# Will this change to a Trainium2 kernel pass its check?

The kernel runs 3 model parts in a row (glmedge, zamba, falcon3) on the 8 cores of one Trainium2 chip. It is written with Tile and Bass and kept as a source tree under src/, which a build step joins into one file. The check builds it, runs it in the instruction-level simulator with the race detector on, and compares the outputs with a reference. The source before the change passes.

## The change

~~~diff
--- a/src/common/arena.py
+++ b/src/common/arena.py
@@ -1,10 +1,9 @@
 from concourse import mybir
 from src.common.types import BF, F32, P
-KB = 1024
 BASE, SIZE = 16512, 212_800
 class Arena:
     def __init__(self, nc, stack):
-        self.nc, self.tensors, self.spans = nc, {}, {}
+        self.nc, self.tensors = nc, {}
         left = nc._sbuf_addr_for_side("left")
         stack.enter_context(nc.sbuf_tensor("arena", [P, BASE - left + SIZE], mybir.dt.uint8))
         self.banks = [nc.alloc_psum_tensor(f"bank{i}", [P, 512], F32) for i in range(8)]
@@ -14,7 +13,6 @@
             size *= n
         assert offset % 32 == 0 and offset + size <= SIZE, (name, offset, size)
         assert name not in self.tensors, name
-        self.spans[name] = (offset, offset + size)
         self.tensors[name] = self.nc.alloc_sbuf_tensor_at(name, list(shape), dtype, offset=BASE + offset)
         return self.tensors[name]
     def __getitem__(self, name):
--- a/src/order1.py
+++ b/src/order1.py
@@ -66,12 +66,12 @@
         do(ffn.gate, 1, 0)
         do(ffn.up, 1, 0)
         do(ffn.turn, 0, 0)
+        do(ffn.gate, 0, 1)
+        do(ffn.turn, 1, 0)
+        do(ffn.up, 0, 1)
         do(ffn.stats, 2)
         do(ffn.gate, 2, 0)
         do(ffn.up, 2, 0)
-        do(ffn.turn, 1, 0)
-        do(ffn.gate, 0, 1)
-        do(ffn.up, 0, 1)
         do(ffn.gate, 1, 1, ffn.turn, 0, 1)
         do(down.product, 0, 0, 1, 2, 3)
     x.scatter(t("recv0")[:, :, 0:256], t("part0")[:, :, 0:256])
--- a/src/order2.py
+++ b/src/order2.py
@@ -20,7 +20,7 @@
         do(steps.widths, 0)
         do(taps.weigh, 0)
     x.gather(t("x1g1")[:], t("pay1")[:])
-    issue("loads5", [k.stream.hold("pay1"), k.stream.hold("part0"), *load2.out(k), *load3.constants(k), *load3.products(k), *load3.out(k)])
+    issue("loads5", [k.stream.hold("pay1"), k.stream.hold("part0"), *load2.out(k), *load3.keys(k, 0), *load3.keys(k, 1), *load3.constants(k), *load3.products(k), *load3.out(k)])
     with section(k, "first") as do:
         do(inproj.gate, 0)
         do(steps.sums, 0)
@@ -42,7 +42,6 @@
         do(scan.mix, 0, 0)
         do(down.pack, 2)
     x.gather(t("x1g2")[:], t("pay2")[:])
-    issue("loads6", [*load3.keys(k, 0), *load3.keys(k, 1)])
     with section(k, "ssm0") as do:
         do(gate.combine, 0)
         do(steps.sums, 1)
@@ -58,6 +57,8 @@
     with section(k, "hand") as do:
         do(scan.fades, 1, 0)
         do(scan.links, 1, 0)
+        do(keys.keys, 0)
+        do(keys.keys, 1)
         do(inproj.stats, 2)
         do(inproj.narrow, 2)
         do(inproj.values, 2)
@@ -70,12 +71,11 @@
         do(hand.hand)
         do(setup3.zeros)
     x.gather(t("h3g")[:], t("pay3")[:])
-    issue("loads7", load3.values(k))
+    issue("loads7", [*load3.keys(k, 2), *load3.keys(k, 3), *load3.values(k)])
     with section(k, "products3") as do:
         do(scan.mix, 1, 0)
         do(scan.fades, 1, 1)
         do(scan.links, 1, 1)
-        do(keys.keys, 0)
         do(scan.mix, 1, 1)
         do(gate.combine, 1)
         do(taps.columns, 2)
@@ -86,11 +86,9 @@
         do(steps.skipped, 2)
         do(gate.turn, 1)
         do(qkv3.products)
-        do(keys.keys, 1)
         do(qkv3.fold)
     x.to_pair(t("q3g")[:], t("q3s")[:])
     x.to_root((k.y[1][0], t("res30")[:]))
-    issue("loads8", [*load3.keys(k, 2), *load3.keys(k, 3)])
     with section(k, "scan2") as do:
         do(scan.mix, 2, 0)
         do(scan.fades, 2, 1)
~~~

## Review

The change moves ffn calls in src/order1.py, moves the key loads and keys.keys calls in src/order2.py, and drops KB and spans from Arena. First question: which lines of src/ still use spans or KB, the names that the change removes?

~~~text
$ grep -rnE 'spans|\bKB\b' src
src/common/arena.py:3:KB = 1024
src/common/arena.py:7:        self.nc, self.tensors, self.spans = nc, {}, {}
src/common/arena.py:17:        self.spans[name] = (offset, offset + size)
src/common/lanes.py:21:        self.k, self.used, self.ends, self.spans, self.marks = k, {}, {}, {}, {}
src/common/lanes.py:31:            span = self.spans.setdefault(name, {})
src/common/lanes.py:36:        span = self.spans.get(name) or {i: lane.count for i, lane in enumerate(self.k.lanes) if lane.count}
~~~

The grep answers that KB occurs on arena.py line 3 alone and that Arena.spans has no reader; the spans in lanes.py belong to another object. Next question: which files exist in src/, so that the homes of keys, ffn, load3 and the section helper can be found?

~~~text
$ wc -l src/*
    1 src/NAME
  206 src/build.py
   47 src/common/arena.py
   39 src/common/consts.py
   23 src/common/ctx.py
   55 src/common/exchange.py
   51 src/common/lanes.py
    2 src/common/loads.py
   15 src/common/norms.py
   31 src/common/partial.py
   19 src/common/payload.py
   15 src/common/plan.py
   35 src/common/stream.py
    8 src/common/types.py
    5 src/common/warm.py
   77 src/falcon3/attend.py
    7 src/falcon3/config.py
   17 src/falcon3/hand.py
   18 src/falcon3/keys.py
   18 src/falcon3/load.py
   20 src/falcon3/out.py
   42 src/falcon3/plan.py
   60 src/falcon3/qkv.py
   20 src/falcon3/setup.py
   59 src/glmedge/attend.py
    9 src/glmedge/config.py
   20 src/glmedge/down.py
   21 src/glmedge/enter.py
   43 src/glmedge/ffn.py
   29 src/glmedge/load.py
   54 src/glmedge/plan.py
   19 src/glmedge/project.py
   54 src/glmedge/qkv.py
   34 src/main.py
   95 src/order1.py
  133 src/order2.py
   36 src/schedule.py
    9 src/zamba/config.py
   47 src/zamba/gate.py
   39 src/zamba/inproj.py
   22 src/zamba/load.py
   39 src/zamba/plan.py
   45 src/zamba/scan.py
   10 src/zamba/setup.py
   64 src/zamba/steps.py
   51 src/zamba/taps.py
 1763 total
~~~

This read asks how the second order file sequences the loads, sections and transfers around the moved keys.keys calls.

~~~text
$ cat -n src/order2.py | sed -n '1,80p'
1	from src.common import warm
2	from src.common.lanes import section
3	from src.falcon3 import attend as attend3
4	from src.falcon3 import hand, keys
5	from src.falcon3 import load as load3
6	from src.falcon3 import out as out3
7	from src.falcon3 import qkv as qkv3
8	from src.falcon3 import setup as setup3
9	from src.glmedge import down, ffn
10	from src.zamba import gate, inproj, scan, steps, taps
11	from src.zamba import load as load2
12	def layer2(k):
13	    t, x, issue = k.t, k.exchange, k.stream.issue
14	    with section(k, "products") as do:
15	        do(inproj.stats, 0)
16	        do(inproj.narrow, 0)
17	        do(down.leave, 1)
18	        do(inproj.values, 0)
19	        do(down.pack, 1)
20	        do(steps.widths, 0)
21	        do(taps.weigh, 0)
22	    x.gather(t("x1g1")[:], t("pay1")[:])
23	    issue("loads5", [k.stream.hold("pay1"), k.stream.hold("part0"), *load2.out(k), *load3.constants(k), *load3.products(k), *load3.out(k)])
24	    with section(k, "first") as do:
25	        do(inproj.gate, 0)
26	        do(steps.sums, 0)
27	        do(warm.warm, 8)
28	        do(taps.shift, 0)
29	        do(inproj.stats, 1)
30	        do(inproj.narrow, 1)
31	        do(taps.columns, 0)
32	        do(steps.rows, 0)
33	        do(steps.scaled, 0)
34	        do(steps.skipped, 0)
35	        do(inproj.values, 1)
36	        do(steps.widths, 1)
37	        do(scan.fades, 0, 0)
38	        do(scan.links, 0, 0)
39	        do(down.leave, 2)
40	        do(taps.weigh, 1)
41	        do(inproj.gate, 1)
42	        do(scan.mix, 0, 0)
43	        do(down.pack, 2)
44	    x.gather(t("x1g2")[:], t("pay2")[:])
45	    issue("loads6", [*load3.keys(k, 0), *load3.keys(k, 1)])
46	    with section(k, "ssm0") as do:
47	        do(gate.combine, 0)
48	        do(steps.sums, 1)
49	        do(taps.shift, 1)
50	        do(gate.turn, 0)
51	        do(taps.columns, 1)
52	        do(steps.rows, 1)
53	        do(steps.scaled, 1)
54	        do(steps.skipped, 1)
55	        do(gate.out, 0, 0, 1, 2, 3)
56	    x.to_root(*((k.y[0][b], t(f"res2{b}")[:]) for b in range(3)))
57	    x.scatter(t("recv0")[:], t("part0")[:])
58	    with section(k, "hand") as do:
59	        do(scan.fades, 1, 0)
60	        do(scan.links, 1, 0)
61	        do(inproj.stats, 2)
62	        do(inproj.narrow, 2)
63	        do(inproj.values, 2)
64	        do(steps.widths, 2)
65	        do(taps.weigh, 2)
66	        do(inproj.gate, 2)
67	        do(steps.sums, 2)
68	        do(taps.shift, 2)
69	        do(gate.leave, 0)
70	        do(hand.hand)
71	        do(setup3.zeros)
72	    x.gather(t("h3g")[:], t("pay3")[:])
73	    issue("loads7", load3.values(k))
74	    with section(k, "products3") as do:
75	        do(scan.mix, 1, 0)
76	        do(scan.fades, 1, 1)
77	        do(scan.links, 1, 1)
78	        do(keys.keys, 0)
79	        do(scan.mix, 1, 1)
80	        do(gate.combine, 1)
~~~

The prior lines showed the old order up to keys.keys 0 on line 78. This read asks which tiles keys.keys reads and writes, and on which engines.

~~~text
$ cat -n src/falcon3/keys.py | sed -n '1,18p'
1	from src.common.types import P
2	def keys(k, piece):
3	    kc, kT, marks = k.t(f"kc{piece % 2}"), k.t(f"kT{piece // 2}"), []
4	    for pair in range(2):
5	        bank = k.tr.hold(k.pe)
6	        for b in range(2):
7	            for e in range(2):
8	                for j in range(2):
9	                    at = ((b * 2 + e) * 2 + j) * P
10	                    flip = k.pe.transpose(bank.bf[:, at : at + P], kc[:, 2 * pair + b, j, e * P : (e + 1) * P], k.t("ident")[:])
11	        full = k.pe.tick(flip)
12	        lane, copy = ((k.dve, k.dve.tensor_copy), (k.act, k.act.copy))[pair]
13	        at = piece % 2 * 4 + 2 * pair
14	        lane.wait(full)
15	        marks.append(lane.tick(copy(kT[:, at : at + 2, :, :], bank.bf.rearrange("p (b e s) -> p b e s", b=2, e=2))))
16	        bank.free(marks[-1])
17	    k.now.post(f"kT{piece}", *marks)
18	    k.last(f"kc{piece % 2}", full)
~~~

The order of calls in order2.py is known up to line 80. This read asks which tiles load3.keys, load3.values, load3.constants and load3.out fill.

~~~text
$ cat -n src/falcon3/load.py | sed -n '1,18p'
1	from src.common.loads import rows
2	from src.falcon3 import config as c
3	def constants(k):
4	    for name in ("cos", "sin"):
5	        yield f"{name}3", k.t(f"{name}3")[:], k.ins[f"falcon3_{name}"][0, :].partition_broadcast(c.SEQ)
6	def keys(k, piece):
7	    past = k.ins["falcon3_k_past"][4 * piece : 4 * piece + 4, 0].rearrange("b (p j) e -> p b j e", j=2)
8	    for j in range(2):
9	        yield f"kc{piece % 2}", k.t(f"kc{piece % 2}")[:, :, j, :], past[:, :, j, :]
10	def products(k):
11	    for first, wide, name in ((0, 256, "q"), (256, 128, "k"), (384, 128, "v")):
12	        yield "w3", k.t("w3")[:, :, first : first + wide], rows(k.ins[f"falcon3_w_{name}"])
13	def out(k):
14	    yield "wo3", k.t("wo3")[:], rows(k.ins["falcon3_w_o"])
15	def values(k):
16	    past = k.ins["falcon3_v_past"][:, 0].rearrange("b (p j) e -> p b j e", j=2)
17	    for j in range(2):
18	        yield "vc", k.t("vc")[:, :, j, :], past[:, :, j, :]
~~~

This read asks at which arena offsets the falcon3 tiles, the key tiles among them, are placed.

~~~text
$ cat -n src/falcon3/plan.py | sed -n '1,42p'
1	from src.common import plan as m
2	from src.common.types import F32, P
3	from src.falcon3 import config as c
4	def place(a):
5	    a.place("w3", m.W_3, [P, c.CHUNKS, 512])
6	    a.place("wo3", m.W_O3, [P, c.CHUNKS, 256])
7	    a.place("vc", m.CACHE_V, [P, c.MINE, 2, c.HD])
8	    for i in range(2):
9	        a.place(f"kc{i}", m.CACHE_K + i * 4096, [P, 4, 2, c.HD])
10	        a.place(f"kT{i}", m.KT + i * 8192, [P, 8, 2, c.PAST])
11	    a.place("qbd", m.W_U2, [P, 2, c.TILES, c.STEP * c.EACH])
12	    a.place("pbd", m.W_U2 + 2176, [P, 2, c.TILES, c.STEP * c.EACH])
13	    a.place("q3g", m.G_3, [c.SEQ, 2, 512])
14	    a.place("m3g", m.G_3 + 8192, [P, 8, 64])
15	    a.place("h3g", m.G_3 + 9216, [P, 8, 80])
16	    a.place("y3g", m.G_3 + 10496, [c.SEQ, 8, 256])
17	    a.place("land", m.A4, [P, 8, 256])
18	    o = m.W_Z2
19	    for i in range(2):
20	        a.place(f"turn{i}", o + i * 3072, [c.SEQ, 6, P], F32)
21	    a.place("qr", o + 6656, [c.SEQ, c.G, 2, P])
22	    a.place("kr", o + 7680, [c.SEQ, 2, P])
23	    a.place("p3", o + 8192, [P, 272], F32)
24	    a.place("p3n", o + 9280, [P, 272])
25	    a.place("mix3", o + 9824, [P, c.HD])
26	    a.place("vn", o + 10336, [c.MINE, c.HD])
27	    a.place("q3s", o + 10848, [c.SEQ, 512])
28	    a.place("y3s", o + 11872, [c.SEQ, 256])
29	    a.place("m3s", o + 12384, [P, 64])
30	    a.place("m3c", o + 12512, [P, c.CHUNKS, c.SEQ])
31	    a.place("q3p", o + 13536, [P, 512])
32	    o = m.A8
33	    a.place("qall", o, [P, 2, c.TILES, 32])
34	    a.place("kTn", o + 1376, [P, 2, c.MINE])
35	    a.place("pTn", o + 1440, [c.MINE, P])
36	    a.place("pay3", o + 512, [P, 80])
37	    a.place("pick", o + 672, [P, c.SEQ])
38	    a.place("half", o + 736, [c.SEQ, c.MINE])
39	    a.place("own", o + 768, [P, c.MINE])
40	    a.place("fold", o + 800, [P, c.SEQ])
41	    a.place("cos3", o + 864, [c.SEQ, P])
42	    a.place("sin3", o + 1120, [c.SEQ, P])
~~~

This read asks how stream.issue and stream.hold queue loads and which waits they place on earlier readers.

~~~text
$ cat -n src/common/stream.py | sed -n '1,35p'
1	RUN = 512
2	class Stream:
3	    DEPTH = 10
4	    def __init__(self, k):
5	        self.k, self.turn = k, 0
6	        self.sems = [k.tc.alloc_semaphore(f"load{i}") for i in range(self.DEPTH)]
7	    def issue(self, name, loads, lane=None, run=RUN):
8	        k, done, landed, held = self.k, {}, {}, []
9	        queue = lane.eng if lane else k.sp
10	        with k.nc.allow_non_contiguous_dma(reason="columns of weights and small constants"):
11	            with k.tc.tile_critical(name=name, done=done):
12	                for tensor, place, source in loads:
13	                    if source is None:
14	                        queue.clobber_nop([queue.lower_ap(place)])
15	                        held.append(k.arena[tensor][:])
16	                        continue
17	                    sem = self.sems[self.turn % self.DEPTH]
18	                    self.turn += 1
19	                    count = landed.get(id(sem), 0)
20	                    if count:
21	                        queue.wait_ge(sem, count)
22	                    for to, of in pieces(place, source, run):
23	                        queue.dma_start(out=to, in_=of).then_inc(sem, 16)
24	                        count += 16
25	                    landed[id(sem)] = count
26	                    done.setdefault((sem, count), []).extend([k.arena[tensor][:], *held])
27	                    held = []
28	    def hold(self, tensor):
29	        place = self.k.arena[tensor][:]
30	        return tensor, place, None
31	def pieces(place, source, run):
32	    width = place.shape[-1]
33	    for first in range(0, width, run):
34	        at = (slice(None),) * (len(place.shape) - 1) + (slice(first, min(first + run, width)),)
35	        yield place[at], source[at]
~~~

This read asks how section and the lanes order calls and what spans, used, ends and marks record.

~~~text
$ cat -n src/common/lanes.py | sed -n '1,51p'
1	from contextlib import contextmanager
2	class Lane:
3	    def __init__(self, tc, eng, name):
4	        self.eng, self.sem = eng, tc.alloc_semaphore(name)
5	        self.start()
6	    def __getattr__(self, name):
7	        return getattr(self.eng, name)
8	    def start(self):
9	        self.count, self.seen = 0, {}
10	    def tick(self, inst):
11	        inst.then_inc(self.sem, 1)
12	        self.count += 1
13	        return self, self.count
14	    def wait(self, *marks):
15	        for lane, count in filter(None, marks):
16	            if self.seen.get(id(lane), 0) < count:
17	                self.eng.wait_ge(lane.sem, count)
18	                self.seen[id(lane)] = count
19	class Section:
20	    def __init__(self, k):
21	        self.k, self.used, self.ends, self.spans, self.marks = k, {}, {}, {}, {}
22	        self.stage = set()
23	    def post(self, name, *marks):
24	        self.marks[name] = marks
25	    def get(self, name):
26	        return self.marks.get(name, ())
27	    def do(self, stage, *args):
28	        before, self.stage = [lane.count for lane in self.k.lanes], set()
29	        stage(self.k, *args)
30	        for name in self.stage:
31	            span = self.spans.setdefault(name, {})
32	            span.update((i, lane.count) for i, lane in enumerate(self.k.lanes) if lane.count > before[i])
33	    def ends_of(self, name):
34	        if name in self.ends:
35	            return self.ends[name]
36	        span = self.spans.get(name) or {i: lane.count for i, lane in enumerate(self.k.lanes) if lane.count}
37	        return [(self.k.lanes[i], count) for i, count in span.items()]
38	@contextmanager
39	def section(k, name):
40	    for lane in k.lanes:
41	        lane.start()
42	    done, k.now = {}, Section(k)
43	    with k.tc.tile_critical(name=name, done=done):
44	        yield k.now.do
45	        for lane in k.lanes:
46	            if lane.count:
47	                done[lane.sem, lane.count] = []
48	        for tensor, whole in k.now.used.items():
49	            for lane, count in k.now.ends_of(tensor):
50	                done.setdefault((lane.sem, count), []).append(whole)
51	    k.now = None
~~~

Each section restarts the counts of the lanes. The plan puts kc at CACHE_K and kT at KT. This read asks what values CACHE_K, KT and the other region names have.

~~~text
$ cat -n src/common/plan.py | sed -n '1,15p'
1	W_QKV, W_O1, W_G, W_U, W_D, W_U1, W_U2 = 0, 16384, 24576, 49152, 73728, 98304, 114688
2	W_Z2, W_O2, W_3, KT = W_QKV, W_G, W_G + 16384, W_G + 32768
3	CACHE_V, CACHE_K, W_O3 = W_U1, W_O1, W_D + 16384
4	G_3 = W_D
5	CONST = 119296
6	A1 = CONST + 12288
7	A2 = A1 + 13056
8	A3 = A2 + 8704
9	A4 = A3 + 13056
10	A5 = A4 + 13056
11	A6 = A5 + 11520
12	A7 = A6 + 7680
13	A8 = A7 + 6144
14	A9 = A8 + 6528
15	END = 212_800
~~~

The plan of layer three refers to regions by name. This read asks which glmedge tiles lie where, for comparison with the kc and kT ranges and for the moved ffn calls.

~~~text
$ cat -n src/glmedge/plan.py | sed -n '1,54p'
1	from src.common import plan as m
2	from src.common.types import F32, P
3	from src.glmedge import config as c
4	def place(a):
5	    a.place("wo1", m.W_O1, [P, c.CHUNKS, c.SLICE])
6	    for i, at in enumerate((m.A2, m.A2 + 4096, m.W_D)):
7	        a.place(f"hT{i}", at, [P, c.CHUNKS, P])
8	    for i in range(2):
9	        a.place(f"wqkv{i}", m.W_QKV + i * 8192, [P, c.CHUNKS // 2, c.QKV])
10	        a.place(f"wg{i}", m.W_G + i * 12288, [P, c.CHUNKS, 384])
11	        a.place(f"wu{i}", m.W_U + i * 12288, [P, c.CHUNKS, 384])
12	    for n in range(4):
13	        a.place(f"wd{n}", m.W_D + n * 6144, [P, c.FCH, 512])
14	    for b in range(c.BLOCKS):
15	        a.place(f"in{b}", m.W_U1 + b * 4096, [P, c.D])
16	        a.place(f"recv{b}", m.A1 + b * 4352, [P, 8, 272])
17	        a.place(f"mixg{b}", m.A3 + b * 4096, [P, 8, 2, P])
18	        a.place(f"x1g{b}", m.A4 + b * 4352, [P, 8, 272])
19	        a.place(f"mixs{b}", m.A8 + b * 512, [P, 2, P])
20	        a.place(f"pay{b}", m.A8 + 1536 + b * 544, [P, 272])
21	    for i in range(2):
22	        a.place(f"part{i}", m.A2 + i * 4352, [P, 8, 272])
23	        a.place(f"sil{i}", m.A6 + i * 768, [P, 384])
24	        a.place(f"hid{i}", m.A6 + 1536 + i * 1536, [P, c.FF])
25	        a.place(f"hidT{i}", m.A6 + 4608 + i * 1536, [P, c.FCH, P])
26	    o = m.A5
27	    a.place("qkT", o, [P, 3, 3, P])
28	    a.place("v1", o + 2304, [P, 3, P])
29	    a.place("qkb0", o + 3072, [P, 3, P])
30	    a.place("qkb1", m.W_U1 + 13056, [P, 3, P])
31	    a.place("rot0", m.W_U1 + 12288, [P, 3, 64], F32)
32	    a.place("rot1", o + 3840, [P, 3, 64], F32)
33	    a.place("rot2", o + 4608, [P, 3, 32, 2], F32)
34	    for i, at in enumerate((o + 5376, m.A6)):
35	        a.place(f"prob{i}", at, [P, 2, 384], F32)
36	        a.place(f"probn{i}", at + 3072, [P, 2, 384])
37	        a.place(f"probT{i}", at + 4608, [P, 2, 3, P])
38	    a.place("x_sl", m.A7, [P, 3, c.SLICE])
39	    for b in range(c.BLOCKS):
40	        a.place(f"res1{b}", m.A7 + 1536 + b * 1024, [P, c.SLICE], F32)
41	        a.place(f"res2{b}", m.A7 + 4608 + b * 512, [P, c.SLICE])
42	    s = m.A8 + 3168
43	    for i, name in enumerate([f"r{n}{b}" for n in range(1, 5) for b in range(3)] + ["soft0", "soft1", "ss4", "r5", "soft3"]):
44	        a.place(name, s + 32 * i, [P, 8], F32)
45	    a.place("gains", s + 544, [P, 32], F32)
46	    for i in range(2):
47	        a.place(f"xb{i}", s + 672 + i * 512, [P, c.SLICE])
48	    a.place("tree", m.A5 + 4096, [P, 4, 256], F32)
49	    a.place("graw", s + 2720, [32, P])
50	    a.place("cos1", s + 2976, [P, 3, 32])
51	    a.place("sin1", s + 3168, [P, 3, 32])
52	    a.place("cos2", m.A9 + 1024, [P, 3, 64])
53	    a.place("junk", m.A9, [P, 512])
54	    a.place("wide", m.A4 + 8704, [P, c.D])
~~~

The moved ffn calls stand in order1.py near line 66. This read asks which waits and tiles ffn.gate, ffn.up, ffn.turn and ffn.stats use.

~~~text
$ cat -n src/glmedge/ffn.py | sed -n '1,43p'
1	from src.common import norms
2	from src.common.types import ACTF, ALU, P
3	from src.glmedge import config as c
4	def stats(k, b):
5	    r = k.t(f"r2{b}")[:, 0:1]
6	    k.now.post(f"r2{b}", norms.gathered(k, r, k.t(f"x1g{b}")[:, :, 256:258], c.D, c.EPS))
7	def gate(k, b, n, *inner):
8	    now, bank, full = k.now, *product(k, b, f"wg{n}", inner)
9	    k.act.wait(full, *now.get(f"r2{b}"), *now.get(f"sil{n} read"))
10	    ready = k.act.tick(k.act.activation(k.t(f"sil{n}")[:], bank.f32[:, 0:384], ACTF.Silu, scale=k.t(f"r2{b}")[:, 0:1]))
11	    bank.free(ready)
12	    now.post(f"sil{n}", ready)
13	def up(k, b, n, *inner):
14	    now, bank, full = k.now, *product(k, b, f"wu{n}", inner)
15	    part = k.t(f"hid{b % 2}")[:, 384 * n : 384 * n + 384]
16	    k.dve.wait(full, *now.get(f"sil{n}"), *now.get(f"r2{b}"), *now.get(f"hid{b % 2}{n} read"))
17	    ready = k.dve.tick(k.dve.scalar_tensor_tensor(part, bank.f32[:, 0:384], k.t(f"r2{b}")[:, 0:1], k.t(f"sil{n}")[:], ALU.mult, ALU.mult))
18	    bank.free(ready)
19	    now.post(f"sil{n} read", ready)
20	    now.post(f"hid{b % 2}{n}", ready)
21	    k.last(f"x1g{b}", full, *now.get(f"r2{b}"))
22	def product(k, b, name, inner=()):
23	    x, w, bank = k.t(f"x1g{b}"), k.t(name), k.mm.hold(k.pe)
24	    for ch in range(c.CHUNKS):
25	        if ch == 8 and inner:
26	            inner[0](k, *inner[1:])
27	        j = ch % 2 * P
28	        mm = k.pe.matmul(bank.f32[:, 0:384], lhsT=x[:, ch // 2, j : j + P], rhs=w[:, ch, :], start=ch == 0, stop=ch == c.CHUNKS - 1)
29	    full = k.pe.tick(mm)
30	    k.last(name, full)
31	    return bank, full
32	def turn(k, b, n):
33	    now, bank, hid = k.now, k.tr.hold(k.pe), k.t(f"hid{b % 2}")
34	    k.pe.wait(*now.get(f"hid{b % 2}{n}"))
35	    for i in range(3):
36	        first = 384 * n + i * P
37	        flip = k.pe.transpose(bank.bf[:, i * P : (i + 1) * P], hid[:, first : first + P], k.t("ident")[:])
38	    full = k.pe.tick(flip)
39	    now.post(f"hid{b % 2}{n} read", full)
40	    k.act.wait(full, *now.get(f"hidT{b % 2} read"))
41	    ready = k.act.tick(k.act.copy(k.t(f"hidT{b % 2}")[:, 3 * n : 3 * n + 3, :], bank.bf[:, 0:384].rearrange("p (i t) -> p i t", t=P)))
42	    bank.free(ready)
43	    now.post(f"hidT{b % 2}{n}", ready)
~~~

The diff shows only the neighbourhood of lines 66 to 77 of order1.py. This read asks for the whole section in which the ffn calls move, with the transfers before and after it.

~~~text
$ cat -n src/order1.py | sed -n '36,95p'
36	        do(qkv.products, 2, 1)
37	        do(attend.turn, 1)
38	        do(attend.mix, 1)
39	        do(qkv.split, 2)
40	    x.columns(1)
41	    with section(k, "project0") as do:
42	        do(project.product, 0)
43	        do(qkv.columns, 2)
44	        do(project.pack, 0)
45	        do(attend.scores, 2)
46	        do(attend.weigh, 2)
47	        do(attend.turn, 2)
48	        do(attend.mix, 2)
49	    x.gather(t("x1g0")[:], t("pay0")[:])
50	    x.columns(2)
51	    with section(k, "project1") as do:
52	        do(project.product, 1)
53	        do(project.pack, 1)
54	    x.gather(t("x1g1")[:], t("pay1")[:])
55	    with section(k, "project2") as do:
56	        do(ffn.stats, 0)
57	        do(ffn.gate, 0, 0)
58	        do(project.product, 2)
59	        do(ffn.up, 0, 0, project.pack, 2)
60	        do(taps.spread)
61	    x.gather(t("x1g2")[:], t("pay2")[:])
62	    issue("loads3", [k.stream.hold("pay0"), *load.ffn(k, "gate", 1), k.stream.hold("pay1"), *load.ffn(k, "up", 1)])
63	    issue("loads4", [k.stream.hold("pay2"), *load.down(k), *load2.first(k), *load2.gate(k)])
64	    with section(k, "ffn01") as do:
65	        do(ffn.stats, 1)
66	        do(ffn.gate, 1, 0)
67	        do(ffn.up, 1, 0)
68	        do(ffn.turn, 0, 0)
69	        do(ffn.stats, 2)
70	        do(ffn.gate, 2, 0)
71	        do(ffn.up, 2, 0)
72	        do(ffn.turn, 1, 0)
73	        do(ffn.gate, 0, 1)
74	        do(ffn.up, 0, 1)
75	        do(ffn.gate, 1, 1, ffn.turn, 0, 1)
76	        do(down.product, 0, 0, 1, 2, 3)
77	    x.scatter(t("recv0")[:, :, 0:256], t("part0")[:, :, 0:256])
78	    with section(k, "ffn2") as do:
79	        do(ffn.up, 1, 1)
80	        do(ffn.turn, 2, 0)
81	        do(ffn.gate, 2, 1, ffn.turn, 1, 1)
82	        do(down.product, 1, 0, 1, 2, 3)
83	        do(down.leave, 0)
84	    x.scatter(t("recv1")[:, :, 0:256], t("part1")[:, :, 0:256])
85	    setup3.constants(k)
86	    with section(k, "ffn3") as do:
87	        do(ffn.up, 2, 1)
88	        do(down.pack, 0)
89	        do(ffn.turn, 2, 1)
90	    x.gather(t("x1g0")[:], t("pay0")[:])
91	    setup.start(k)
92	    with section(k, "down2") as do:
93	        do(warm.warm, 8)
94	        do(down.product, 2, 0, 1, 2, 3)
95	    x.scatter(t("recv2")[:, :, 0:256], t("part0")[:, :, 0:256])
~~~

The printed lines clear two items: ffn marks match their tiles, and kc at 16384 to 24576 shares bytes with wo1. Left unread, among others: taps.shift, taps.columns, exchange.py and attend3. The check is to show whether the changed kernel passes.

## Verdict

1. The change reorders ffn01, loads kc0 and kc1 in loads5, runs keys 0 and 1 in hand, loads pieces 2 and 3 in loads7, and drops KB and Arena.spans, which the first grep shows unused.
2. ffn: order1.py now runs up(0,1) before up(2,0), on different halves of hid0. ffn.py lines 9 and 16 wait for "sil read" and "hid read"; turn(0,0) still precedes up(2,0), up(1,0) gate(2,0), and up(0,1) gate(1,1). Closed.
3. Memory: kc is 16384 to 24576, shared with wo1; project.product 2 in project2 precedes. kT is 57344 to 73728, wu0 and wu1 bytes; ffn3 precedes. Closed.
4. kc reload: keys.py line 18 marks the last transpose; loads7 follows hand, so its DMA waits for that mark. Closed.
5. Counts: loads5 gains four key loads, on 10 semaphores. stream.py lines 19 to 21 wait before reuse. Closed.
6. taps.columns and SP use in exchange.py were not read, so they stay open, of low weight.
7. The kc reload weighs most and is ordered; a pass is likely.

Forecast: passes.

## The check

~~~text
tile_stack_glmedge_zamba_falcon3.py: 44 modules, 1598 lines
Relative error of output 0 in the simulator: 4.263e-03
Relative error of output 1 in the simulator: 6.478e-03
Relative error of output 2 in the simulator: 7.307e-03
1 passed
~~~

## What the pass rests on

The check passed with three relative errors below one percent. The kc reload in loads7 rests on the mark of keys.py line 18. This read asks whether x.gather puts anything on the SP queue that would hold loads7 back anyway.

~~~text
$ cat -n src/common/exchange.py | sed -n '1,55p'
1	from concourse import mybir
2	from concourse.libnrt import CoreAddress, get_dma_mask_from_physical, logical_to_physical_core_id
3	from src.common.types import CORES, GROUP, RAW
4	class Exchange:
5	    def __init__(self, k, buffers, rounds):
6	        self.k, self.turn, self.sent = k, 0, []
7	        self.cc = k.stack.enter_context(k.tc.collective(replica_groups=GROUP, shared_outs=buffers, sems=rounds))
8	    def send(self, out, src, **pattern):
9	        out, src = out.bitcast(RAW), src.bitcast(RAW)
10	        sem = self.cc.sems[self.turn]
11	        self.turn += 1
12	        inc = self.cc.remote_dma_broadcast_einops(out, src, remote_sem=sem, **pattern)
13	        self.cc.wait_inc(sem, inc, acquire=[out])
14	    def gather(self, out, mine):
15	        self.send(out, mine, repeat="R p f -> S p R f")
16	    def scatter(self, out, parts):
17	        self.send(out, parts, rearrange="R p S f -> S p R f")
18	    def columns(self, b):
19	        mixg, mixs = self.k.t(f"mixg{b}")[:], self.k.t(f"mixs{b}")[:]
20	        self.gather(mixg.rearrange("p r h t -> p r (h t)"), mixs.rearrange("p h t -> p (h t)"))
21	    def store(self, order, *pairs):
22	        for arm in self.k.tc.SwitchCoreId([mybir.EngineType.SP]):
23	            for out, landed in pairs if arm.logical % CORES == 0 else ():
24	                out = out.rearrange(f"p (r f) -> {order}", r=CORES)
25	                self.k.sp.dma_start(out=out, in_=landed.rearrange(f"p r f -> {order}"))
26	    def rows(self, layer, b):
27	        return self.k.outs[layer][b * 128 : (b + 1) * 128, :]
28	    def to_root(self, *pairs):
29	        self.direct(pairs, lambda rank: [0], lambda rank: rank, range(CORES), lambda rank: rank == 0)
30	    def to_pair(self, out, mine):
31	        both = lambda rank: [rank - rank % 2, rank - rank % 2 + 1]
32	        self.direct([(out, mine)], both, lambda rank: rank % 2, None, lambda rank: True)
33	    def direct(self, pairs, targets, slot, senders, receives):
34	        sems = self.cc.sems[self.turn : self.turn + 2 * len(pairs)]
35	        self.turn += len(sems)
36	        self.sent += [(local, targets) for local in sems[1::2]]
37	        for arm in self.k.tc.SwitchCoreId([mybir.EngineType.Pool]):
38	            rank, core, mask = chip(arm)
39	            for (out, mine), sem, local in zip(pairs, sems[0::2], sems[1::2]):
40	                out, mine = out.bitcast(RAW), mine.bitcast(RAW)
41	                for to in targets(rank):
42	                    at, route = CoreAddress.from_physical(core(to)), mask(rank, to)
43	                    self.cc.remote_dma(out[:, slot(rank)], mine, remote_sem=sem, pid=at.pnc, routing_id=at.rid, dma_engine_mask=route, local_sem=local)
44	                if receives(rank):
45	                    total = sum(mask(src, rank).bit_count() for src in senders or targets(rank))
46	                    self.cc.wait_inc(sem, total, acquire=[out])
47	    def settle(self):
48	        for arm in self.k.tc.SwitchCoreId([mybir.EngineType.Pool]):
49	            rank, _, mask = chip(arm)
50	            for local, targets in self.sent:
51	                self.cc.wait_inc(local, sum(mask(rank, to).bit_count() for to in targets(rank)), block_collective=True)
52	def chip(arm):
53	    rank = arm.logical % CORES
54	    core = lambda r: logical_to_physical_core_id(arm.logical - rank + r, arm.node_id_4)
55	    return rank, core, lambda src, dst: get_dma_mask_from_physical(core(src), core(dst))
~~~

This search asks whether the docs speak of the race detector.

~~~text
$ grep -rnE '[Rr]ace detector|RaceCondition|happens.before' docs
(library or docs, not printed)
~~~

Exchange.py sends through collective calls; SP appears there in store alone, and the store calls in order2.py come after loads7. Does the check fail when keys.py line 18 releases kc one PE tick early?

The mark on keys.py line 18 tells Tile when keys.keys has finished with kc0 and kc1, so that the loads of pieces 2 and 3 in loads7 each wait for the last transpose in section hand that reads their own kc tile. With the count one lower, the mark names the tick of the first pair, and the loads may overwrite kc while PE still reads the second pair. Nothing read so far holds SP back there, so the race detector should report the write by DMA against the transposes.

~~~diff
--- a/src/falcon3/keys.py
+++ b/src/falcon3/keys.py
@@ -15,5 +15,5 @@
         marks.append(lane.tick(copy(kT[:, at : at + 2, :, :], bank.bf.rearrange("p (b e s) -> p b e s", b=2, e=2))))
         bank.free(marks[-1])
     k.now.post(f"kT{piece}", *marks)
-    k.last(f"kc{piece % 2}", full)
+    k.last(f"kc{piece % 2}", (k.pe, full[1] - 1))
 
~~~

Data race: the race detector likely raises RaceCondition on kc0, between a transpose of the second pair on PE in section hand and a load of piece 2 in loads7.

~~~text
tile_stack_glmedge_zamba_falcon3.py: 44 modules, 1598 lines
E   concourse.bass_interp.WorkerRaceCondition: Worker process crashed during simulation: 1 (exit code 1), 2 (exit code 1), 3 (exit code 1), 4 (exit code 1), 5 (exit code 1), 6 (exit code 1), 7 (exit code 1), 8 (exit code 1)
E   Worker 1 raised bass_rust.RaceCondition: Single-core race (core 0)
E   READ(timed_kernel/kc0_239) without proper synchronization with prior op WRITE(timed_kernel/kc0_239) that updates load5 to 96, but this READ only waited on load5 >= 80. The prior op is SDMA packets on HWDGE queue of SP (qSPDynamicHW) engines 0,1,2,3,4,5,6,7,8,9,10,11,12,13,14,15 (#48 on engine 0).
E   Prior Instruction I-3915 :  SP DMACopy wait:S[pe]>=106 out=[dt.bfloat16@timed_kernel/kc0_239_set:[[2048, 128], [512, 4], [1, 256]]] in=[dt.bfloat16@falcon3_k_past_set+524288:[[512, 128], [65536, 4], [1, 256]]] queue=qSPDynamicHW mode=Copy oob_is_err=True cce_op=AluOpType.bypass single_packet=False ant_dge_precooked=True  update:S[load5]+=16 layer=timed_kernel
E   Current Instruction I-3686 :  PE Matmult wait:S[act]>=78 out=[dt.bfloat16@bank4_set:[[1024, 128], [1, 128]]] in=[dt.bfloat16@timed_kernel/ident_94_set:[[128, 128], [1, 128]], dt.bfloat16@timed_kernel/kc0_239_set+1024:[[2048, 128], [1, 128]]] start_tensor_calc=True stop_tensor_calc=True is_transpose=True tile_size=(128, 128) tile_position=(0, 0)  layer=timed_kernel
E   Prior WRITE AP: PhysicalAccessPattern(ap=[[2048, 128], [512, 4], [1, 256]], offset=0, dtype=dt.bfloat16, dynamic_ap_info=None, memref='timed_kernel/kc0_239', memsetref='timed_kernel/kc0_239_set', shape_register=None, bass_ap=None)
E   Current READ AP: PhysicalAccessPattern(ap=[[2048, 128], [1, 128]], offset=1024, dtype=dt.bfloat16, dynamic_ap_info=None, memref='timed_kernel/kc0_239', memsetref='timed_kernel/kc0_239_set', shape_register=None, bass_ap=None)
E   Shadow view of prior WRITE:842
E   Shadow view of current READ:1001
E   Prior Instruction Traceback:
E     File "test_sim_stack_glmedge_zamba_falcon3.py", line 1161, in test_tile_stack_glmedge_zamba_falcon3
E       _rtest()
E     File "test_sim_stack_glmedge_zamba_falcon3.py", line 867, in test_tile_stack_glmedge_zamba_falcon3
E       _ret = tile_stack_glmedge_zamba_falcon3_kernel(tc, ins, outs)
E     File "src/main.py:34, in tile_stack_glmedge_zamba_falcon3_kernel
E       schedule__run(common_ctx__Ctx(tc, ins, outs, stack))
E     File "src/schedule.py:17, in schedule__run
E       order2__layer2(k)
E     File "src/order2.py:74, in order2__layer2
E       issue("loads7", [*falcon3_load__keys(k, 2), *falcon3_load__keys(k, 3), *falcon3_load__values(k)])
E     File "src/common/stream.py:23, in issue
E       queue.dma_start(out=to, in_=of).then_inc(sem, 16)
E   Current Instruction Traceback:
E     File "test_sim_stack_glmedge_zamba_falcon3.py", line 1161, in test_tile_stack_glmedge_zamba_falcon3
E       _rtest()
E     File "test_sim_stack_glmedge_zamba_falcon3.py", line 867, in test_tile_stack_glmedge_zamba_falcon3
E       _ret = tile_stack_glmedge_zamba_falcon3_kernel(tc, ins, outs)
E     File "src/main.py:34, in tile_stack_glmedge_zamba_falcon3_kernel
E       schedule__run(common_ctx__Ctx(tc, ins, outs, stack))
E     File "src/schedule.py:17, in schedule__run
E       order2__layer2(k)
E     File "src/order2.py:60, in order2__layer2
E       do(falcon3_keys__keys, 0)
E     File "src/common/lanes.py:29, in do
E       stage(self.k, *args)
E     File "src/falcon3/keys.py:10, in falcon3_keys__keys
E       flip = k.pe.transpose(bank.bf[:, at : at + common_types__P], kc[:, 2 * pair + b, j, e * common_types__P : (e + 1) * common_types__P], k.t("ident")[:])
E   caused by RuntimeError: in instruction I-3686: OpDebugInfo(OpDebugInfoData { op_name: None, tensorizer_id: None, filename: Some("tile_stack_glmedge_zamba_falcon3.py"), lineno: Some(932), bass_funcname: Some("falcon3_keys__keys"), kernel_name: Some("test_tile_stack_glmedge_zamba_falcon3:timed_kernel"), 
E   (The other workers' errors are in this exception's `raised`, and on stderr.)
1 failed
~~~

## Why

The change moves keys.keys 0 and 1 into section hand and refills kc0 and kc1 in loads7, after that section. In src/falcon3/keys.py, line 18 gives the PE count of each call's last transpose as the release mark of kc. With that count lowered by one, the race detector raised RaceCondition on kc0: an SP load from loads7, waiting for pe at 106, against a transpose of keys.keys 0 that reads kc0. The changed kernel with the full count passed. The runs do not isolate the reordered ffn calls or the four key loads added to loads5; they show just that these pass together.

With kc released at the count of the last transpose the refill held, and with kc released one count earlier it raced with a transpose that reads kc0.

Read before the verdict: src/order2.py:1-80, src/falcon3/keys.py:1-18, src/falcon3/load.py:1-18, src/falcon3/plan.py:1-42, src/common/stream.py:1-35, src/common/lanes.py:1-51, src/common/plan.py:1-15, src/glmedge/plan.py:1-54, src/glmedge/ffn.py:1-43, src/order1.py:36-95.
